# Will this change to a Trainium2 kernel pass its check?

The kernel runs 3 model parts in a row (tinystar, lstm, stablelm) on the 8 cores of one Trainium2 chip. It is written with Tile and Bass and kept as a source tree under src/, which a build step joins into one file. The check builds it, runs it in the instruction-level simulator with the race detector on, and compares the outputs with a reference. The source before the change passes.

## The change

~~~diff
--- a/src/common/order.py
+++ b/src/common/order.py
@@ -47,6 +47,9 @@
     def alone(self, c, lane, *tensors):
         self.hand(lane, *tensors)
         lane.mark(lane.engine.copy(c.spark[:], c.minus_half[:]) if lane is self.act else lane.engine.engine_nop())
+    def hold(self, lane, n, *tensors):
+        self.hands.append((lane, n, tensors))
+        self.sp.engine.keepalive_nop([self.sp.engine.lower_ap(t[:]) for t in tensors])
     def early(self, lane, *tensors):
         lane.engine.clobber_nop([lane.engine.lower_ap(t[:]) for t in tensors])
     def give(self, what, lane, n=None):
--- a/src/common/warm.py
+++ b/src/common/warm.py
@@ -5,4 +5,9 @@
     if n:
         s.pe.mark(last)
         s.done(s.pe, arena.pairs[bank // 2])
+def pace(s, arena, bank, lhs, rhs, n, cycles=240):
+    for _ in range(n):
+        s.pe.wait_self()
+        s.lanes.nc.tensor.nop(cycle_cnt=cycles)
+        warm(s, arena, bank, lhs, rhs, 1)
 
--- a/src/duet.py
+++ b/src/duet.py
@@ -1,7 +1,7 @@
 from src.common import norm
 from src.common.order import Section
 from src.common.types import Act
-from src.common.warm import warm
+from src.common.warm import pace
 from src.lstm import cell, project, start, steps
 from src.stablelm import attend, heads, load, output
 class Duet:
@@ -23,11 +23,13 @@
         self.drive(0, range(4), (1,))(s)
     def columns(self, s):
         load.columns(s, self.arena, self.c, self.sl, 4)
-    def warm(self, n):
+    def pace(self, n, bank=5):
         def piece(s):
-            warm(s, self.arena, 5, self.c.ident[:], self.ls.w_back[:, 0, :], n)
+            pace(s, self.arena, bank, self.c.ident[:], self.ls.w_back[:, 0, :], n)
             s.done(s.pe, self.c.ident)
         return piece
+    def stored(self, *tensors):
+        return lambda s: s.hold(s.dve, s.stated, *tensors)
     def own_inputs(self, s):
         project.own_columns(s, self.c, self.ls, s.dve)
     def own_rows(self, *steps):
@@ -43,8 +45,6 @@
                 project.rows(s, self.arena, self.c, self.ls, n, 7, s.dve)
             project.first_rows(s, self.arena, self.ls, n, 6)
         return piece
-    def turned(self, s):
-        heads.turned(s, self.arena, self.c, self.sl)
     def own_columns(self, s):
         load.own_input(s, self.c, self.sl, self.own)
     def qkv(self, part):
@@ -72,24 +72,25 @@
     def finished(self, half):
         return lambda s: self.decode.finish(s, half)
     def pieces(self):
-        low, high = (0, 1), (2, 3)
+        low, high, y0, y1 = (0, 1), (2, 3), list(self.outputs.y0.values()), self.outputs.y1
         return (
-            (self.second_drive, self.pump(3), self.drive(1, low), self.turn(6)),
-            (self.drive(1, high), self.own_inputs, self.columns, self.pump(2), self.first_rows(0), self.drive(2, low), self.turn(2), self.decode.prepare),
-            (self.first_rows(1), self.pump(2, behind=True), self.drive(2, high), self.turn(4)),
-            (self.turned, self.qkv(0), self.qkv(1), self.rotate),
-            (self.own_columns, self.pump(4), self.queries, self.drive(3, low + high), self.scores(0), self.rows(0), self.own_rows(2)),
-            (self.pump(4), self.scores(1), self.scores(2), self.rows(1), self.weigh(0), self.weigh(1), self.rows(2), self.spread(0), self.spread(1),
-             self.own_rows(3)),
-            (self.pump(2), self.scores(3), self.rows(3), self.weigh(2), self.weigh(3), self.mixed(0), self.spread(2), self.spread(3), self.own_rows(4)),
-            (self.qkv(2), self.mixed(1), self.taken(0), self.finished(0), self.own_rows(5, 6), self.mixed(2), self.mixed(3)),
+            (self.second_drive, self.pump(3), self.drive(1, (0,)), self.pace(1), self.drive(1, (1,)), self.pace(3), self.turn(6)),
+            (self.drive(1, high), self.own_inputs, self.pump(2), self.drive(2, low), self.first_rows(0), self.columns, self.pace(3), self.turn(2)),
+            (self.first_rows(1), self.pump(2, behind=True), self.drive(2, high), self.pace(5), self.decode.prepare, self.turn(4)),
+            (self.drive(3, low), self.pace(1), self.drive(3, high), self.own_rows(2), self.stored(*y0[:2])),
+            (self.own_columns, self.pump(2), self.qkv(0), self.qkv(1), self.rotate, self.own_rows(3), self.pace(1)),
+            (self.pump(4), self.qkv(2), self.queries, self.scores(0), self.rows(0), self.scores(1), self.pace(1, 3), self.stored(*y0[2:4])),
+            (self.pump(4), self.scores(2), self.own_rows(4), self.rows(1), self.weigh(0), self.scores(3), self.weigh(1), self.rows(2), self.rows(3), self.spread(0),
+             self.spread(1), self.mixed(0)),
+            (self.weigh(2), self.weigh(3), self.own_rows(5), self.mixed(1), self.taken(0), self.finished(0), self.spread(2),
+             self.spread(3), self.own_rows(6), self.mixed(2), self.mixed(3), self.stored(*y0[4:], *y1[:2])),
         )
     def sends(self):
         ls, sl, out = self.ls, self.sl, self.outputs
         first = lambda n, *rows: [lambda: self.exchange.to_first(*(out.rows(ls, i) for i in rows), kept=[out.tokens(ls, n)])]
         store = lambda *ns: [lambda: out.store_tokens(*ns)]
-        return (first(0), first(1), [lambda: self.exchange.gather(sl.x[:], ls.first[:])], first(2) + store(0, 1), first(3), first(4, 0) + store(2, 3),
-                first(5) + [lambda: out.store_rows(0)], store(4, 5))
+        return (first(0), first(1), [lambda: self.exchange.gather(sl.x[:], ls.first[:])], first(2) + store(0, 1), first(3, 0), first(4) + store(2, 3),
+                first(5, 1), store(4, 5) + [lambda i=i: out.store_rows(i) for i in range(2)])
     def run(self, outputs):
         self.outputs = outputs
         lanes, arena, c, ls, sl = self.lanes, self.arena, self.c, self.ls, self.sl
@@ -101,12 +102,12 @@
             self.keys.turn(s, 6)
         for n, (pieces, sends) in enumerate(zip(self.pieces(), self.sends())):
             steps.run(lanes, arena, c, ls, n, self.exchange, pieces, sends, self.rows_beside if n == 2 else None)
-            if n == 2:
+            if n == 3:
                 with Section(lanes, "statistics") as s:
                     heads.statistics(s, sl)
                 norm.power(lanes, c, sl, self.exchange.cc.last_trigger)
                 with Section(lanes, "centre") as s:
-                    heads.centre(s, sl)
+                    heads.turned(s, arena, c, sl, heads.centre(s, sl))
         with Section(lanes, "mix") as s:
             self.taken(1)(s)
             self.finished(1)(s)
@@ -115,11 +116,11 @@
             self.exchange.gather(sl.mixall[half][:].rearrange("p r u b -> p r (u b)"), sl.mixt[half][:].rearrange("p u b -> p (u b)"))
         output.run(lanes, arena, sl, 0)
         output.run(lanes, arena, sl, 1)
-        rows = [outputs.rows(ls, i) for i in (1, 2, 3)]
+        rows = [outputs.rows(ls, i) for i in (2, 3)]
         last = [(sl.y2all[half][part], sl.y2[half][part], lambda r, half=half, part=part: sl.y2all[half][part, r, :], range(8))
                 for half, part in enumerate((slice(0, 64), slice(64, 128)))]
-        self.exchange.to_first(*rows, *last, settle=ls.y0[:])
-        for i in (1, 2, 3):
+        self.exchange.to_first(rows[0], last[0], rows[1], last[1], settle=ls.y0[:])
+        for i in (2, 3):
             outputs.store_rows(i)
         for half in range(2):
             outputs.store_last(sl.y2all[half], half)
--- a/src/lstm/steps.py
+++ b/src/lstm/steps.py
@@ -24,8 +24,8 @@
         cell.advance(s, arena, p, i, t, add)
         s.give(p.w_back.name, s.pe)
         s.done(s.pe, p.w_back, state, arena.pairs[i % 2])
-        s.sp.wait(s.dve, s.dve.n)
-        lanes.nc.sync.nop()
+        s.stated = s.dve.n
+        s.sp.wait(s.dve, s.stated)
         for piece in pieces:
             piece(s)
     exchange.gather(p.state[n][:], p.send[t][:])
--- a/src/outputs.py
+++ b/src/outputs.py
@@ -26,5 +26,5 @@
             self.nc.sync.dma_start(out=rows, in_=self.y1[i][:, t, :].rearrange("(r b) n -> r b n", r=8), cond=self.pid < 1)
     def store_last(self, y2, half):
         rows = slice(half * 64, half * 64 + 64)
-        self.nc.sync.dma_start(out=self.outs[2][rows, :], in_=y2[rows].rearrange("b r n -> b (r n)"), cond=self.pid < 1)
+        self.nc.scalar.dma_start(out=self.outs[2][rows, :], in_=y2[rows].rearrange("b r n -> b (r n)"), cond=self.pid < 1)
 
--- a/src/schedule.py
+++ b/src/schedule.py
@@ -33,7 +33,7 @@
         for load in loads:
             load.over(slots[slot])
     return [*first, *second[:3], w_back, w_in, h0a, h0b, b_in, w_own, *second[3:], c0, *values[:2], *keys[:12], *w_q, *keys[12:15], *w_v, *w_k,
-            keys[15], *values[2:8], *values[10:12], *w_o, *values[8:10], *values[12:]]
+            keys[15], *values[2:12], *w_o, *values[12:]]
 def run(tc, ins, outs):
     nc = tc.nc
     arena, lanes = Arena(nc), Lanes(tc, DMAS)
--- a/src/stablelm/attend.py
+++ b/src/stablelm/attend.py
@@ -14,8 +14,10 @@
             lane.wait(other, n)
     def prepare(self, s):
         for t in (self.p.qx, *self.p.px):
-            s.dve.mark(self.nc.vector.memset(t[:], 0.0))
-        s.done(s.dve, self.p.qx, *self.p.px)
+            out = t[:].rearrange("p a b c -> p (a b c)").rearrange("p (a n) -> p a n", n=2 * P)
+            zero = self.c.ones[:].unsqueeze(1).to_broadcast([P, out.shape[1], 2 * P])
+            s.act.mark(self.nc.scalar.activation(out, zero, Act.Copy, scale=0.0))
+        s.done(s.act, self.p.qx, self.c.ones, *self.p.px)
     def scores(self, s, g):
         nc, p, bank = self.nc, self.p, SCORES[g]
         s.claim(s.pe, bank, ("gates", bank // 2))
--- a/src/stablelm/heads.py
+++ b/src/stablelm/heads.py
@@ -8,13 +8,12 @@
     norm.finish_stats(s, p, EPS, p.x, norm.beside(p.x[:]))
 def centre(s, p):
     out, x = p.xn[:].rearrange("p (r n) -> p r n", n=P), norm.features(p.x[:])
-    for h in range(2):
-        norm.centre(s, out[:, 4 * h:4 * h + 4], x[:, 4 * h:4 * h + 4], p)
+    ready = [norm.centre(s, out[:, 4 * h:4 * h + 4], x[:, 4 * h:4 * h + 4], p) for h in range(2)]
     s.done(s.dve, p.mv, p.rstd, p.xn, p.x)
-def turned(s, arena, c, p):
+    return max(ready)
+def turned(s, arena, c, p, ready):
     for h, lane in enumerate((s.dve, s.act)):
-        s.claim(s.pe, 6 + h)
-        n = moves.turn(s, c, arena.bank16(6 + h), [p.xn[:, k * P:(k + 1) * P] for k in TURNED[h]])
+        n = norm.turn(s, c, 6 + h, arena.bank16(6 + h), [p.xn[:, k * P:(k + 1) * P] for k in TURNED[h]], ready)
         lane.wait(s.pe, n)
         scaled(s, lane, arena, p, h)
     s.done(s.pe, p.xn, c.ident, arena.pairs[3])
~~~

## Review

The diff adds hold, which appends to hands a lane, a count and tensors, and issues a keepalive on the sp engine. This read of src/common/order.py, the file of the first hunk, asks how hands, mark, claim, done and wait_self are built and who consumes the entries.

~~~text
$ cat -n src/common/order.py | sed -n '1,80p'
1	class Lane:
2	    def __init__(self, engine, sem):
3	        self.engine, self.sem, self.n, self.seen = engine, sem, 0, {}
4	    def mark(self, inst, by=1):
5	        inst.then_inc(self.sem, by)
6	        self.n += by
7	        return self.n
8	    def wait(self, other, n):
9	        if n > self.seen.get(other, 0):
10	            self.engine.wait_ge(other.sem, n)
11	            self.seen[other] = n
12	    def wait_self(self):
13	        self.wait(self, self.n)
14	class Lanes:
15	    def __init__(self, tc, dmas):
16	        nc = tc.nc
17	        self.tc, self.nc = tc, nc
18	        self.spare = [tc.alloc_semaphore(f"dma{i}") for i in range(dmas)]
19	        self.pe = Lane(nc.tensor, tc.alloc_semaphore("lane_pe"))
20	        self.act = Lane(nc.scalar, tc.alloc_semaphore("lane_act"))
21	        self.dve = Lane(nc.vector, tc.alloc_semaphore("lane_dve"))
22	        self.pool = Lane(nc.gpsimd, tc.alloc_semaphore("lane_pool"))
23	        self.sp = Lane(nc.sync, None)
24	        self.dmas = []
25	    def dma(self):
26	        lane = Lane(None, self.spare.pop(0))
27	        self.dmas.append(lane)
28	        return lane
29	class Section:
30	    def __init__(self, lanes, name):
31	        self.lanes, self.name, self.keys, self.credits, self.arrivals = lanes, name, {}, {}, {}
32	        self.ends, self.hands, self.banks = {}, [], {}
33	        self.pe, self.act, self.dve, self.pool, self.sp = lanes.pe, lanes.act, lanes.dve, lanes.pool, lanes.sp
34	    def _all(self):
35	        return [self.pe, self.act, self.dve, self.pool, self.sp, *self.lanes.dmas]
36	    def __enter__(self):
37	        for lane in self._all():
38	            lane.n, lane.seen = 0, {}
39	        self.guard = self.lanes.tc.tile_critical(name=self.name, done=self.keys)
40	        self.guard.__enter__()
41	        return self
42	    def done(self, lane, *tensors):
43	        self.banks.update({(lane, t.name): (lane.n, t) for t in tensors if t.name.startswith("banks")})
44	        self.ends.setdefault(lane, {}).update((t.name, t) for t in tensors if not t.name.startswith("banks"))
45	    def hand(self, lane, *tensors, skip=0):
46	        self.hands.append((lane, lane.n + skip, tensors))
47	    def alone(self, c, lane, *tensors):
48	        self.hand(lane, *tensors)
49	        lane.mark(lane.engine.copy(c.spark[:], c.minus_half[:]) if lane is self.act else lane.engine.engine_nop())
50	    def early(self, lane, *tensors):
51	        lane.engine.clobber_nop([lane.engine.lower_ap(t[:]) for t in tensors])
52	    def give(self, what, lane, n=None):
53	        self.credits.setdefault(what, []).append((lane, lane.n if n is None else n))
54	    def claim(self, lane, *what):
55	        for one in what:
56	            for other, n in self.credits.pop(one, ()):
57	                lane.wait(other, n)
58	    def arrived(self, lane, tensor):
59	        for dma, n in self.arrivals.get(tensor.name, ()):
60	            lane.wait(dma, n)
61	    def load(self, lane, out, in_, *tensors, engine=None, run=None):
62	        cap = {"max_dma_last_dim": run} if run else {}
63	        n = lane.mark((engine or self.lanes.nc.sync).dma_start(out=out, in_=in_, **cap), 16)
64	        if tensors:
65	            self.done(lane, *tensors)
66	        return n
67	    def __exit__(self, *args):
68	        if args[0] is None:
69	            for (lane, _), (n, bank) in self.banks.items():
70	                self.keys.setdefault((lane.sem, n), []).append(bank[:])
71	            for lane, n, tensors in self.hands:
72	                self.keys.setdefault((lane.sem, min(n, lane.n)), []).extend(t[:] for t in tensors)
73	            for lane in self._all():
74	                if lane.n:
75	                    self.keys.setdefault((lane.sem, lane.n), []).extend(t[:] for t in self.ends.get(lane, {}).values())
76	        return self.guard.__exit__(*args)
~~~

Order.py shows mark increments per instruction, wait skips counts already seen, and claim waits only on credits that give recorded. Hands become done keys at count n, capped at the lane's last count. The diff's pace calls wait_self, nop and warm in src/common/warm.py. This read asks what warm writes, whether it claims a bank, and what it marks.

~~~text
$ cat -n src/common/warm.py | sed -n '1,7p'
1	def warm(s, arena, bank, lhs, rhs, n):
2	    s.claim(s.pe, bank)
3	    for _ in range(n):
4	        last = s.lanes.nc.tensor.matmul(arena.bank(bank), lhsT=lhs, rhs=rhs, start=True, stop=True)
5	    if n:
6	        s.pe.mark(last)
7	        s.done(s.pe, arena.pairs[bank // 2])
~~~

The diff reorders pieces in src/duet.py and puts pace with bank 5 or bank 3 between them. This read of src/duet.py asks what the drive, turn, qkv and own_rows pieces call, and in what order they stood before.

~~~text
$ cat -n src/duet.py | sed -n '1,80p'
1	from src.common import norm
2	from src.common.order import Section
3	from src.common.types import Act
4	from src.common.warm import warm
5	from src.lstm import cell, project, start, steps
6	from src.stablelm import attend, heads, load, output
7	class Duet:
8	    def __init__(self, lanes, arena, c, ls, sl, keys, stream, exchange, ins, vectors):
9	        self.lanes, self.arena, self.c, self.ls, self.sl, self.stream, self.exchange = lanes, arena, c, ls, sl, stream, exchange
10	        self.keys, self.decode = keys, attend.Decode(lanes.nc, arena, c, sl)
11	        self.own, self.vectors, self.ins = lanes.dma(), vectors, ins
12	    def turn(self, n):
13	        return lambda s: self.keys.turn(s, n)
14	    def pump(self, n, behind=False):
15	        def piece(s):
16	            if behind:
17	                s.sp.wait(s.dve, s.dve.n)
18	            self.stream.pump(s, n)
19	        return piece
20	    def drive(self, i, quarters, step=(0, 1)):
21	        return lambda s: cell.drive(s, self.arena, self.c, self.ls, i, quarters, step)
22	    def second_drive(self, s):
23	        self.drive(0, range(4), (1,))(s)
24	    def columns(self, s):
25	        load.columns(s, self.arena, self.c, self.sl, 4)
26	    def warm(self, n):
27	        def piece(s):
28	            warm(s, self.arena, 5, self.c.ident[:], self.ls.w_back[:, 0, :], n)
29	            s.done(s.pe, self.c.ident)
30	        return piece
31	    def own_inputs(self, s):
32	        project.own_columns(s, self.c, self.ls, s.dve)
33	    def own_rows(self, *steps):
34	        def piece(s):
35	            for n in steps:
36	                project.rows(s, self.arena, self.c, self.ls, n, 7, s.act)
37	        return piece
38	    def rows_beside(self, s):
39	        project.rows(s, self.arena, self.c, self.ls, 1, 7, s.dve)
40	    def first_rows(self, n):
41	        def piece(s):
42	            if n == 0:
43	                project.rows(s, self.arena, self.c, self.ls, n, 7, s.dve)
44	            project.first_rows(s, self.arena, self.ls, n, 6)
45	        return piece
46	    def turned(self, s):
47	        heads.turned(s, self.arena, self.c, self.sl)
48	    def own_columns(self, s):
49	        load.own_input(s, self.c, self.sl, self.own)
50	    def qkv(self, part):
51	        return lambda s: heads.project(s, self.arena, self.c, self.sl, part)
52	    def rotate(self, s):
53	        heads.rotate(s, self.sl)
54	    def queries(self, s):
55	        heads.spread(s, self.arena, self.c, self.sl, self.decode)
56	    def scores(self, g):
57	        return lambda s: self.decode.scores(s, g)
58	    def rows(self, *groups):
59	        return lambda s: self.decode.rows(s, *groups)
60	    def weigh(self, g):
61	        return lambda s: self.decode.weigh(s, g)
62	    def spread(self, g):
63	        return lambda s: self.decode.spread(s, g)
64	    def mixed(self, g):
65	        return lambda s: self.decode.mix(s, g)
66	    def taken(self, half):
67	        def piece(s):
68	            self.decode.take(s, 2 * half)
69	            self.decode.take(s, 2 * half + 1)
70	            self.decode.new_weights(s, half)
71	        return piece
72	    def finished(self, half):
73	        return lambda s: self.decode.finish(s, half)
74	    def pieces(self):
75	        low, high = (0, 1), (2, 3)
76	        return (
77	            (self.second_drive, self.pump(3), self.drive(1, low), self.turn(6)),
78	            (self.drive(1, high), self.own_inputs, self.columns, self.pump(2), self.first_rows(0), self.drive(2, low), self.turn(2), self.decode.prepare),
79	            (self.first_rows(1), self.pump(2, behind=True), self.drive(2, high), self.turn(4)),
80	            (self.turned, self.qkv(0), self.qkv(1), self.rotate),
~~~

The diff drops sync.nop in src/lstm/steps.py and sets s.stated there. This read of that file asks what stands between cell.advance and the pieces, which bank pairs the step holds, and where the sends are issued.

~~~text
$ cat -n src/lstm/steps.py | sed -n '1,60p'
1	from src.common.order import Section
2	from src.common.warm import warm
3	from src.lstm import cell
4	from src.lstm.config import OUT
5	def run(lanes, arena, c, p, n, exchange, pieces, after, beside=None):
6	    i, t = divmod(n, 2)
7	    with Section(lanes, f"step{n}") as s:
8	        s.early(s.pe, arena.pairs[i % 2])
9	        s.early(s.act, p.gate, p.prod, arena.pairs[i % 2])
10	        s.early(s.dve, p.gate, p.prod, *p.cell, p.send[t])
11	        state = p.state[n - 1] if n else p.h0t
12	        if n == 0:
13	            for q in cell.ORDER:
14	                cell.back(s, arena, p, 0, 0, q, state)
15	            warm(s, arena, 4, c.ident[:], p.w_back[:, 0, :], 8)
16	            s.done(s.pe, c.ident)
17	        def add(q):
18	            if q == OUT and beside:
19	                beside(s)
20	            if n == 0:
21	                cell.drive(s, arena, c, p, 0, (q,), (0,))
22	                return s.pe.n
23	            return s.pe.mark(cell.back(s, arena, p, i, t, q, state))
24	        cell.advance(s, arena, p, i, t, add)
25	        s.give(p.w_back.name, s.pe)
26	        s.done(s.pe, p.w_back, state, arena.pairs[i % 2])
27	        s.sp.wait(s.dve, s.dve.n)
28	        lanes.nc.sync.nop()
29	        for piece in pieces:
30	            piece(s)
31	    exchange.gather(p.state[n][:], p.send[t][:])
32	    for piece in after:
33	        piece()
~~~

Warm writes a whole bank with start and claims just the bank name; steps.py gives w_back at line 25 before pieces, while pace reads w_back on pe later. Section entry resets counts. This read of src/lstm/cell.py, which steps.py and duet.py call, asks which banks drive, back and advance write and what lanes read them.

~~~text
$ cat -n src/lstm/cell.py | sed -n '1,75p'
1	from src.common.types import P, Act, Alu
2	from src.lstm.config import CELL, FORGET, FT, IN, KT, OUT, SEQS
3	ORDER = (FORGET, IN, CELL, OUT)
4	def gate(arena, i, t, q):
5	    bank = t if q in (FORGET, CELL) else 1 - t
6	    return arena.bank(2 * (i % 2) + bank)[:, q * SEQS:(q + 1) * SEQS]
7	def fold(s, p):
8	    both = p.w_in[:, 0:2, :]
9	    s.dve.mark(s.lanes.nc.vector.tensor_tensor(both, both, p.w_in[:, FT:KT, :], Alu.add))
10	    s.hand(s.dve, p.w_in)
11	def drive(s, arena, c, p, i, quarters, steps=(0, 1)):
12	    nc = s.lanes.nc
13	    s.claim(s.pe, ("gates", i % 2))
14	    for q in quarters:
15	        for t in steps:
16	            out = gate(arena, i, t, q)
17	            for k in range(FT):
18	                nc.tensor.matmul(out, lhsT=p.w_in[:, k, q * P:(q + 1) * P], rhs=p.inputs(2 * i + t, k), start=i > 0 and q == IN and k == 0, stop=False,
19	                                 skip_group_check=True)
20	            last = nc.tensor.matmul(out, lhsT=p.b_in[:, q * P:(q + 1) * P], rhs=c.ones[:, 0:SEQS], start=False, stop=False, skip_group_check=True)
21	    s.pe.mark(last)
22	    s.done(s.pe, p.w_in, p.b_in, *(p.xt[min(2 * i + t, 1)] for t in steps), c.ones, arena.pairs[i % 2])
23	def back(s, arena, p, i, t, q, state):
24	    for k in range(KT):
25	        last = s.lanes.nc.tensor.matmul(gate(arena, i, t, q), lhsT=p.w_back[:, k, q * P:(q + 1) * P], rhs=state[:, k, :],
26	                                        start=i + t == 0 and q in (FORGET, IN) and k == 0, stop=k == KT - 1, skip_group_check=True)
27	    return last
28	def advance(s, arena, p, i, t, add):
29	    nc = s.lanes.nc
30	    old, new = p.cell[t], p.cell[1 - t]
31	    over = {CELL: FORGET, OUT: IN}
32	    read = {}
33	    for q in ORDER:
34	        if q in over:
35	            s.pe.wait(s.act, read[over[q]])
36	        s.act.wait(s.pe, add(q))
37	        read[q] = s.act.mark(nc.scalar.activation(p.gate[:, q, :], gate(arena, i, t, q), Act.Tanh, scale=1.0 if q == CELL else 0.5))
38	        if q == FORGET:
39	            s.dve.wait(s.act, read[q])
40	            s.dve.mark(nc.vector.scalar_tensor_tensor(p.prod[:, 1, :], p.gate[:, q, :], 1.0, old[:], Alu.add, Alu.mult))
41	        if q == CELL:
42	            s.dve.wait(s.act, read[q])
43	            s.dve.mark(nc.vector.scalar_tensor_tensor(p.prod[:, 0, :], p.gate[:, IN, :], 1.0, p.gate[:, q, :], Alu.add, Alu.mult))
44	            s.dve.wait_self()
45	            summed = s.dve.mark(nc.vector.tensor_tensor(p.prod[:, 1, :], p.prod[:, 0, :], p.prod[:, 1, :], Alu.add))
46	    s.give(("gates", i % 2), s.act)
47	    s.done(s.act, arena.pairs[i % 2])
48	    s.act.wait(s.dve, summed)
49	    n = s.act.mark(nc.scalar.activation(p.prod[:, 0, :], p.prod[:, 1, :], Act.Tanh, scale=0.5))
50	    s.dve.wait(s.act, read[OUT])
51	    s.dve.mark(nc.vector.tensor_scalar(p.gate[:, OUT, :], p.gate[:, OUT, :], 0.5, 0.5, Alu.mult, Alu.add))
52	    s.dve.wait_self()
53	    s.dve.mark(nc.vector.tensor_scalar(new[:], p.prod[:, 1, :], 0.5, None, Alu.mult))
54	    s.dve.wait(s.act, n)
55	    s.hand(s.act, p.gate, p.prod)
56	    s.dve.mark(nc.vector.tensor_tensor(p.send[t][:], p.gate[:, OUT, :], p.prod[:, 0, :], Alu.mult))
57	    s.hand(s.dve, p.send[t])
58	    s.hand(s.dve, p.gate, p.prod, *p.cell, skip=1)
~~~

Pace in the diff reads w_back and writes banks 5 and 3. This grep over src asks who else names w_back, the bank pairs, bank16, claims, gives, hand or alone.

~~~text
$ grep -rnE 'w_back|\.claim\(|\.give\(|pairs\[|bank16\(|\.hand\(|\.alone\(' src
src/duet.py:28:            warm(s, self.arena, 5, self.c.ident[:], self.ls.w_back[:, 0, :], n)
src/tinystar/start.py:23:    ps = arena.bank16(6)[:, 0:2 * P]
src/tinystar/start.py:27:    s.done(s.act, p.maskt, arena.pairs[3])
src/tinystar/start.py:28:    s.done(s.pe, arena.pairs[3])
src/tinystar/start.py:59:        s.done(s.pe, arena.pairs[2], c.ident)
src/tinystar/start.py:60:        s.done(s.dve, arena.pairs[2])
src/tinystar/project.py:18:    ends = [norm.turn(s, c, 6 + h, arena.bank16(6 + h), [p.xn[:, k::KT] for k in ks], ready) for h, (_, ks) in enumerate(halves)]
src/tinystar/project.py:24:        ps = arena.bank16(6 + h)
src/tinystar/project.py:40:    s.hand(s.dve, p.kv)
src/tinystar/project.py:41:    s.done(s.dve, arena.pairs[0])
src/tinystar/project.py:42:    s.done(s.pe, p.wkv[l], arena.pairs[0])
src/tinystar/project.py:47:        s.claim(s.pe, bank)
src/tinystar/project.py:58:            s.give(bank, lane)
src/tinystar/project.py:59:            s.done(lane, arena.pairs[bank // 2])
src/tinystar/project.py:78:        s.claim(s.pe, 5)
src/tinystar/ffn.py:23:    s.done(s.pe, arena.pairs[1])
src/tinystar/ffn.py:32:            s.done(s.dve, arena.pairs[1])
src/tinystar/ffn.py:34:            s.hand(s.act, p.x32)
src/tinystar/ffn.py:35:            s.done(s.act, arena.pairs[1])
src/tinystar/ffn.py:39:            s.done(lane, arena.pairs[1])
src/tinystar/ffn.py:71:        s.hand(lane, p.part)
src/tinystar/ffn.py:89:            s.hand(lane, p.ht)
src/tinystar/ffn.py:90:        s.done(s.dve, p.mv, p.rstd, p.xn, p.vec[l], p.x32, pairs[3])
src/tinystar/ffn.py:91:        s.done(s.act, p.vec[l], pairs[3])
src/tinystar/ffn.py:93:        s.done(s.pe, p.xn, c.ident, pairs[3], ups[0])
src/tinystar/ffn.py:102:        s.hand(s.act, p.hid)
src/tinystar/ffn.py:105:        s.done(s.act, p.vec[l], pairs[0], pairs[2], pairs[3])
src/tinystar/ffn.py:106:        s.done(s.dve, pairs[3])
src/tinystar/ffn.py:114:        s.done(s.pe, pairs[1])
src/tinystar/attend.py:29:        s, p, high, ps = self.s, self.p, slice(E, P), self.arena.bank16(5)
src/tinystar/attend.py:37:        self.claim(bank, *([bank + 1] if m > 1 else []))
src/tinystar/attend.py:58:        self.claim(3)
src/tinystar/attend.py:70:        self.claim(bank)
src/tinystar/attend.py:91:            self.claim(bank)
src/tinystar/attend.py:110:        ps = self.arena.bank16(3)[0:E, 0:4 * P]
src/tinystar/attend.py:112:        self.claim(3)
src/tinystar/attend.py:158:                    a.claim(bank)
src/tinystar/load.py:33:    ps = arena.bank16(bank)[:, 0:n]
src/tinystar/load.py:39:    s.give(bank, s.dve, s.dve.mark(nc.vector.tensor_copy(p.vec[l][:, B_KV:B_KV + 1], ps[:, HEADS:n])))
src/schedule.py:31:    w_back, w_in, h0a, h0b, c0, b_in, w_own = lstm_load.loads(ins, c, ls)
(143 lines in all)
~~~

Cell.py line 6 puts gates of i=3 in banks 2 and 3, and lines 18-20 leave the drive sums unfinished there; the grep was cut before src/stablelm. pace(1, 3) in step 5 follows drive(3) in step 3. This grep asks where SCORES and the other stablelm banks lie, and which claim them.

~~~text
$ grep -rnE 'SCORES|MIXED|bank\(|bank16\(|claim\(|give\(|pairs\[|^[A-Z_, ]+ = ' src/stablelm
src/stablelm/config.py:1:BATCH, D, HEADS, E, PAST = 128, 2048, 4, 64, 128
src/stablelm/config.py:2:HALF = D // 2
src/stablelm/config.py:3:KT = D // 128
src/stablelm/config.py:4:OWN = HEADS * E
src/stablelm/config.py:5:RUN = 4 * E
src/stablelm/config.py:6:GROUPS, PER = 4, 32
src/stablelm/config.py:7:CHUNK = 8
src/stablelm/config.py:8:PARTS = PER // CHUNK
src/stablelm/config.py:9:ROT = 8
src/stablelm/config.py:10:EPS = 1e-6
src/stablelm/config.py:11:SCALE = 0.125
src/stablelm/output.py:8:        ps, pair = arena.bank(2 + 2 * half)[rows, 0:OWN], arena.pairs[1 + half]
src/stablelm/plan.py:4:KB = 1024
src/stablelm/plan.py:5:VALUES = (("ring", 45 * KB), ("ring", 18 * KB), ("ring", 27 * KB), ("ring", 36 * KB), ("raw", 0), ("ring", 0), ("keys", 0), ("keys", 8 * KB))
src/stablelm/attend.py:5:SCORES = MIX = (4, 5, 0, 1)
src/stablelm/attend.py:20:        nc, p, bank = self.nc, self.p, SCORES[g]
src/stablelm/attend.py:21:        s.claim(s.pe, bank, ("gates", bank // 2))
src/stablelm/attend.py:22:        ps = self.arena.bank(bank)[:, 0:P].rearrange("p (h b) -> p h b", b=PER)
src/stablelm/attend.py:24:            s.claim(s.pe, ("turned", keys.name))
src/stablelm/attend.py:34:            s.give(keys.name, s.pe)
src/stablelm/attend.py:35:        s.done(s.pe, p.qx, self.arena.pairs[bank // 2], *p.keys[PARTS * g:PARTS * (g + 1)])
src/stablelm/attend.py:37:        return self.arena.bank(SCORES[g])[:, P:2 * P]
src/stablelm/attend.py:42:            counts.append(moves.copy(s, s.act, p.scores[:, g, :], self.arena.bank(SCORES[g])[:, 0:P]))
src/stablelm/attend.py:43:            s.done(s.act, p.scores, self.arena.pairs[SCORES[g] // 2])
src/stablelm/attend.py:48:            s.done(s.pe, p.scores, self.arena.pairs[SCORES[g] // 2], self.c.ident32)
src/stablelm/attend.py:50:        nc, p, pair = self.nc, self.p, self.arena.pairs[SCORES[g] // 2]
src/stablelm/attend.py:59:        s.give(SCORES[g], s.act)
src/stablelm/attend.py:87:        s.claim(s.pe, bank)
src/stablelm/attend.py:89:        ps = self.arena.bank(bank)[:, 0:8 * PER]
src/stablelm/attend.py:98:        s.done(s.pe, p.px[g], self.arena.pairs[bank // 2], *p.values[PARTS * g:PARTS * (g + 1)])
src/stablelm/attend.py:100:        p, pair = self.p, self.arena.pairs[MIX[g] // 2]
src/stablelm/attend.py:101:        src = self.arena.bank(MIX[g])[:, 0:8 * PER].rearrange("p (b h s) -> p s h b", h=HEADS, s=2)
src/stablelm/attend.py:107:            s.give(MIX[g], lane)
src/stablelm/attend.py:114:        s.claim(s.pe, 6)
src/stablelm/attend.py:115:        s.give(6, s.dve, regroup(s, self.p, self.arena.bank(6), self.p.stat[:, 5, :], self.p.stat[:, 6, :], half, rows))
src/stablelm/attend.py:121:        s.claim(s.pe, 2 + half)
src/stablelm/attend.py:122:        ps = self.arena.bank(2 + half)[rows, 0:OWN]
src/stablelm/attend.py:126:        s.done(s.pe, self.arena.pairs[1])
src/stablelm/attend.py:129:        s.claim(s.dve, "qkv")
src/stablelm/attend.py:135:        s.done(s.dve, self.arena.pairs[1])
(74 lines in all)
~~~

This grep over src/lstm asks for the values of SEQS, FORGET, IN, CELL and OUT.

~~~text
$ grep -rnE 'SEQS|w_back|^[A-Z_, ]+ = |bank\(|claim\(|give\(|pairs\[' src/lstm
src/lstm/config.py:1:STEPS, SEQS, HID = 8, 96, 1024
src/lstm/config.py:2:KT = HID // 128
src/lstm/config.py:3:FT = 6
src/lstm/config.py:4:FIRST_I, PER = 32, 12
src/lstm/config.py:5:IN, FORGET, CELL, OUT = range(4)
src/lstm/config.py:6:AHEAD = (1, STEPS - 1)
src/lstm/start.py:4:from src.lstm.config import AHEAD, FIRST_I, KT, PER, SEQS
src/lstm/start.py:14:        s.done(lane, arena.pairs[3])
src/lstm/start.py:17:    s.done(s.pe, p.y0, c.ident, arena.pairs[3])
src/lstm/start.py:26:    n = moves.turn(s, c, ps, [p.h0[k // 4][:, k % 4 * P:(k % 4 + 1) * P] for k in range(KT)], slice(0, SEQS))
src/lstm/start.py:29:    moves.copy_after(s, s.dve, by_core(p.h0t[:]), natural(ps[:, 0:KT * SEQS]), (s.pe, n))
src/lstm/start.py:32:    n = s.pe.mark(nc.tensor.transpose(ps[:, 0:SEQS], p.c0[:], c.ident[0:SEQS, 0:SEQS]))
src/lstm/start.py:33:    moves.copy_after(s, s.act, by_core(p.cell[0][:].unsqueeze(1)), natural(ps[:, 0:SEQS]), (s.pe, n))
src/lstm/start.py:35:    s.done(s.pe, *p.h0, p.c0, c.ident, arena.pairs[2])
src/lstm/start.py:36:    s.done(s.dve, arena.pairs[2])
src/lstm/start.py:37:    s.done(s.act, p.cell[0], arena.pairs[2])
src/lstm/project.py:5:from src.lstm.config import AHEAD, FT, KT, PER, SEQS
src/lstm/project.py:6:FIRST = (slice(0, SEQS), slice(SEQS, P))
src/lstm/project.py:13:    lane.mark(copy(p.natural[:].rearrange("p (b r) -> p r b", r=8), c.ident[0:SEQS, 0:SEQS].rearrange("p (r b) -> p r b", r=8)))
src/lstm/project.py:14:    s.give(p.xown.name, lane)
src/lstm/project.py:18:    ps = arena.bank(bank)[0:SEQS, 0:P]
src/lstm/project.py:19:    s.claim(s.pe, bank, p.xown.name)
src/lstm/project.py:23:    k = s.pe.mark(nc.tensor.matmul(ps, lhsT=c.ones[:, 0:SEQS], rhs=p.b_in[:, 4 * P:], start=False, stop=True))
src/lstm/project.py:24:    s.done(s.pe, p.w_own, p.state[n], p.xown, p.b_in, c.ident, c.ones, arena.pairs[bank // 2])
src/lstm/project.py:26:    s.give(bank, lane, k)
src/lstm/project.py:27:    s.give(("rows", n), lane, k)
src/lstm/project.py:29:    s.done(lane, arena.pairs[bank // 2])
src/lstm/project.py:32:    ps = arena.bank(bank)[part, 0:P]
src/lstm/project.py:33:    s.claim(s.pe, bank, ("rows", n))
src/lstm/project.py:36:    s.give(bank, s.dve, moves.copy_after(s, s.dve, features(out), ps, (s.pe, n)))
src/lstm/project.py:40:    s.done(s.pe, p.natural, arena.pairs[bank // 2])
src/lstm/project.py:42:    s.done(s.dve, arena.pairs[bank // 2])
src/lstm/cell.py:2:from src.lstm.config import CELL, FORGET, FT, IN, KT, OUT, SEQS
src/lstm/cell.py:3:ORDER = (FORGET, IN, CELL, OUT)
src/lstm/cell.py:6:    return arena.bank(2 * (i % 2) + bank)[:, q * SEQS:(q + 1) * SEQS]
src/lstm/cell.py:13:    s.claim(s.pe, ("gates", i % 2))
src/lstm/cell.py:20:            last = nc.tensor.matmul(out, lhsT=p.b_in[:, q * P:(q + 1) * P], rhs=c.ones[:, 0:SEQS], start=False, stop=False, skip_group_check=True)
src/lstm/cell.py:22:    s.done(s.pe, p.w_in, p.b_in, *(p.xt[min(2 * i + t, 1)] for t in steps), c.ones, arena.pairs[i % 2])
src/lstm/cell.py:25:        last = s.lanes.nc.tensor.matmul(gate(arena, i, t, q), lhsT=p.w_back[:, k, q * P:(q + 1) * P], rhs=state[:, k, :],
src/lstm/cell.py:46:    s.give(("gates", i % 2), s.act)
(60 lines in all)
~~~

Warm calls matmul without skip_group_check, unlike drive. This grep in lib/concourse asks where the simulator handles skip_group_check, and what a start matmul over an open sum does, an error or a plain overwrite.

~~~text
$ grep -rnE 'skip_group_check|pending_group|accumulation group|zero_region|pending_zero' lib/concourse
(library or docs, not printed)
~~~

Attend.py line 5 puts SCORES in banks 4, 5, 0 and 1; config.py line 5 makes IN gate 0. The lib/ matches of this grep were a kernel, stubs and a comment in numerics/pe.py, so the error question stays open. This grep asks how wide arena.bank and w_back are, from their definitions.

~~~text
$ grep -rnE 'def bank|def bank16|banks|self\.w_back|w_back =|pairs =|\.drive\(|ident =' src
src/duet.py:21:        return lambda s: cell.drive(s, self.arena, self.c, self.ls, i, quarters, step)
src/duet.py:23:        self.drive(0, range(4), (1,))(s)
src/duet.py:77:            (self.second_drive, self.pump(3), self.drive(1, low), self.turn(6)),
src/duet.py:78:            (self.drive(1, high), self.own_inputs, self.columns, self.pump(2), self.first_rows(0), self.drive(2, low), self.turn(2), self.decode.prepare),
src/duet.py:79:            (self.first_rows(1), self.pump(2, behind=True), self.drive(2, high), self.turn(4)),
src/duet.py:81:            (self.own_columns, self.pump(4), self.queries, self.drive(3, low + high), self.scores(0), self.rows(0), self.own_rows(2)),
src/tinystar/ffn.py:15:def bank(arena, h):
src/tinystar/ffn.py:73:    pairs = arena.pairs
src/tinystar/attend.py:16:    def claim(self, *banks):
src/tinystar/attend.py:17:        for bank in banks:
src/tinystar/attend.py:111:        out, ident = ps.rearrange("p (h m i) -> p m h i", h=PER, i=ROWS), self.c.ident[:].rearrange("p (h i) -> p h i", i=ROWS)
src/common/arena.py:28:        self.pairs = [nc.alloc_psum_tensor(f"banks{2 * i}{2 * i + 1}", [P, 1024], F32) for i in range(4)]
src/common/arena.py:34:    def bank(self, i, n=1):
src/common/arena.py:37:    def bank16(self, i, n=1):
src/common/order.py:32:        self.ends, self.hands, self.banks = {}, [], {}
src/common/order.py:43:        self.banks.update({(lane, t.name): (lane.n, t) for t in tensors if t.name.startswith("banks")})
src/common/order.py:44:        self.ends.setdefault(lane, {}).update((t.name, t) for t in tensors if not t.name.startswith("banks"))
src/common/order.py:69:            for (lane, _), (n, bank) in self.banks.items():
src/common/consts.py:8:        self.ident = region.take("ident", [P, P], BF16)
src/lstm/plan.py:30:        self.w_back = raw.take("ls_w_back", [P, KT, 4 * P], BF16)
src/lstm/steps.py:21:                cell.drive(s, arena, c, p, 0, (q,), (0,))
~~~

The diff moves qkv, turned, centre and statistics, which live in src/stablelm/heads.py. This read asks which banks they use and whether they avoid banks 2 and 3 while the early drive(3) sums wait there.

~~~text
$ cat -n src/stablelm/heads.py | sed -n '1,75p'
1	from src.common import moves, norm
2	from src.common.types import P, Alu, Axis
3	from src.stablelm.config import BATCH, E, EPS, GROUPS, HEADS, KT, OWN, PER, ROT
4	TURNED = (range(0, 5), range(5, 8))
5	def twice(h):
6	    return (*TURNED[h], *(8 + k for k in TURNED[h]))
7	def statistics(s, p):
8	    norm.finish_stats(s, p, EPS, p.x, norm.beside(p.x[:]))
9	def centre(s, p):
10	    out, x = p.xn[:].rearrange("p (r n) -> p r n", n=P), norm.features(p.x[:])
11	    for h in range(2):
12	        norm.centre(s, out[:, 4 * h:4 * h + 4], x[:, 4 * h:4 * h + 4], p)
13	    s.done(s.dve, p.mv, p.rstd, p.xn, p.x)
14	def turned(s, arena, c, p):
15	    for h, lane in enumerate((s.dve, s.act)):
16	        s.claim(s.pe, 6 + h)
17	        n = moves.turn(s, c, arena.bank16(6 + h), [p.xn[:, k * P:(k + 1) * P] for k in TURNED[h]])
18	        lane.wait(s.pe, n)
19	        scaled(s, lane, arena, p, h)
20	    s.done(s.pe, p.xn, c.ident, arena.pairs[3])
21	def scaled(s, lane, arena, p, h):
22	    ps = arena.bank16(6 + h)
23	    for k in twice(h):
24	        i = k % 8 - TURNED[h][0]
25	        norm.scale(s, lane, p.ht[:, k, :], ps[:, i * P:(i + 1) * P], p.vec[:, k:k + 1], p.vec[:, KT + k:KT + k + 1])
26	    s.give(6 + h, lane)
27	    s.give(("ht", h), lane)
28	    s.done(lane, p.ht, p.vec, arena.pairs[3])
29	def project(s, arena, c, p, n):
30	    nc = s.lanes.nc
31	    bank, cols = 6 + n % 2, slice(n * OWN, (n + 1) * OWN)
32	    s.claim(s.pe, bank)
33	    ps = arena.bank(bank)[:, 0:OWN]
34	    for h in range(2):
35	        s.claim(s.pe, ("ht", h))
36	        for k in twice(h):
37	            nc.tensor.matmul(ps, lhsT=p.ht[:, k, :], rhs=p.w[n][:, k, :], start=k == 0, stop=False)
38	    k = s.pe.mark(nc.tensor.matmul(ps, lhsT=c.ones[:, 0:P], rhs=p.bias[:, cols], start=False, stop=True))
39	    s.give(p.w[n].name, s.pe, k)
40	    lane = s.dve if n % 2 else s.act
41	    s.give(bank, lane, moves.copy_after(s, lane, p.qkv[:, cols], ps, (s.pe, k)))
42	    s.give("qkv", lane)
43	    s.hand(s.pe, p.ht)
44	    s.done(s.pe, p.w[n], p.bias, c.ones, arena.pairs[3])
45	    s.done(lane, p.qkv, arena.pairs[3])
46	def rotate(s, p):
47	    nc = s.lanes.nc
48	    x = p.qkv[:, 0:2 * OWN].rearrange("p (h t r) -> p h t r", h=2 * HEADS, r=ROT)[:, :, 0:2, :]
49	    a, b = (p.rot[:, i, :].rearrange("p (h t r) -> p h t r", t=2, r=ROT) for i in range(2))
50	    s.claim(s.dve, "qkv")
51	    s.dve.wait_self()
52	    s.dve.mark(nc.vector.tensor_tensor(a, x, p.cs[:, 0:2, :].unsqueeze(1).to_broadcast([P, 2 * HEADS, 2, ROT]), Alu.mult))
53	    for t in range(2):
54	        one = p.cs[:, 2 + t:3 + t, :].to_broadcast([P, 2 * HEADS, ROT])
55	        s.dve.mark(nc.vector.tensor_tensor(b[:, :, t, :], x[:, :, 1 - t, :], one, Alu.mult))
56	    s.dve.wait_self()
57	    n = s.dve.mark(nc.vector.tensor_tensor(x, a, b, Alu.add))
58	    s.dve.wait_self()
59	    q, k = p.qkv[:, 0:OWN], p.qkv[:, OWN:2 * OWN]
60	    s.dve.mark(nc.vector.tensor_tensor(k, q, k, Alu.mult))
61	    s.dve.wait_self()
62	    s.dve.mark(nc.vector.tensor_reduce(p.stat[:, 7, :], k.rearrange("p (h e) -> p h e", e=E), axis=Axis.X, op=Alu.add))
63	    moves.copy_after(s, s.act, p.qd[:], q, (s.dve, n))
64	    s.done(s.dve, p.qkv, p.rot, p.cs, p.stat)
65	    s.done(s.act, p.qkv, p.qd)
66	def regroup(s, p, ps, values, out, picks, rows=slice(0, P)):
67	    nc, n = s.lanes.nc, rows.stop - rows.start
68	    spread = p.conv[:, picks, 0:n].rearrange("p (c j) -> p c j", j=PER)
69	    cols = n // PER
70	    first = rows.start // PER
71	    wide = values[:, first:first + cols].unsqueeze(2).to_broadcast([P, cols, PER])
72	    k = s.dve.mark(nc.vector.tensor_tensor(spread, wide, p.place[:].unsqueeze(1).to_broadcast([P, cols, PER]), Alu.mult))
73	    s.pe.wait(s.dve, k)
74	    k = s.pe.mark(nc.tensor.matmul(ps[rows, 0:GROUPS], lhsT=p.conv[:, picks, 0:n], rhs=p.quarter[:], start=True, stop=True))
75	    k = moves.copy_after(s, s.dve, out[rows], ps[rows, 0:GROUPS], (s.pe, k))
~~~

W_back is 4*P wide per slice by plan.py line 30, and heads.project and turned use banks 6 and 7, so those moves avoid banks 2 and 3. This read of src/common/arena.py lines 20 to 42 asks whether arena.bank(3) is the upper half of pairs[1], and how many columns it returns.

~~~text
$ cat -n src/common/arena.py | sed -n '20,42p'
20	        self.at += -(-size // 32) * 32
21	        assert self.at <= self.end, f"{name} ends {self.at - self.end} bytes behind region {self.name}"
22	        return self.arena.place(name, shape, dtype, at)
23	class Arena:
24	    def __init__(self, nc):
25	        self.nc = nc
26	        self.base = -(-nc.sbuf_base // 32) * 32
27	        self.slab = nc.alloc_sbuf_tensor("arena", [P, END + 32], U8)
28	        self.pairs = [nc.alloc_psum_tensor(f"banks{2 * i}{2 * i + 1}", [P, 1024], F32) for i in range(4)]
29	    def place(self, name, shape, dtype, at):
30	        return self.nc.alloc_sbuf_tensor_at(name, list(shape), dtype, offset=self.base + at)
31	    def region(self, name, skip=0):
32	        start, size = REGIONS[name]
33	        return Region(self, name, start + skip, size - skip)
34	    def bank(self, i, n=1):
35	        first = i % 2 * 512
36	        return self.pairs[i // 2][:, first:first + 512 * n]
37	    def bank16(self, i, n=1):
38	        return self.bank(i, n).bitcast(BF16)
~~~

Arena.py lines 34-36 answer it: bank(3) is columns 512 to 1023 of pairs[1], all 512 columns, the bank in which cell.gate places i=3 sums. The width matches w_back at 4*P. One remaining question is what the check reports on the changed kernel.

## Verdict

1. The change moves drive(3) from step 4, where it was one piece, to step 3, where it is two, and adds pace(1, 3) to step 5. 2. cell.py line 6 puts the gates of i=3 in banks 2 and 3; lines 18-20 leave their input and bias sums there with stop=False until steps 6 and 7. 3. In step 5, i is 2, so the cell uses banks 0 and 1. Pace calls warm, which claims the number 3 but not ("gates", 1), and credits are per section. warm.py line 4 then writes arena.bank(3), 512 columns (arena.py 34-36), with start=True; w_back is 4*P wide (plan.py 30). 4. The 4*96 gate columns of bank 3 are replaced by w_back rows. In steps 6 and 7, cell.py line 26 has start=False for i=3 and adds the recurrent product to them: FORGET and CELL of step 7, IN and OUT of step 6. No later drive(3) stands in the changed pieces. 5. Drive, pace and back are on pe in order, so no race guards or reports this; the values are finite. 6. Qkv and turned use banks 6 and 7 (heads.py 16-17, 31), scores 4, 5, 0, 1 (attend.py 5), so they leave banks 2 and 3 alone. 7. Open: the hold counts, the keepalive without sync.nop, prepare on act, the values order, the new sends, pace's late read of w_back, and whether the simulator objects to a start over an open sum. The overwrite weighs most: wrong values.

Forecast: wrong values.

## The check

~~~text
tile_stack_tinystar_lstm_stablelm.py: 35 modules, 1747 lines
Relative error of output 0 in the simulator: 4.566e-03
Relative error of output 1 in the simulator: 1.085e-01
Relative error of output 2 in the simulator: 5.971e-03
E   AssertionError: relative error 1.084754e-01 > 2e-2 in output 1
E   assert 0.10847539119069609 < 0.02
1 failed
~~~

## Finding the cause

Output 1 alone misses its bound, at 0.108 against 0.02, which agrees with lost i=3 gate sums in bank 3. The diff sends pace(1, 3) after scores(1), which holds bank 5. This read asks what heads.spread, the queries piece of the same step, does with banks 6 and 7 and which credits it gives.

~~~text
$ cat -n src/stablelm/heads.py | sed -n '66,110p'
66	    nc, n = s.lanes.nc, rows.stop - rows.start
67	    spread = p.conv[:, picks, 0:n].rearrange("p (c j) -> p c j", j=PER)
68	    cols = n // PER
69	    first = rows.start // PER
70	    wide = values[:, first:first + cols].unsqueeze(2).to_broadcast([P, cols, PER])
71	    k = s.dve.mark(nc.vector.tensor_tensor(spread, wide, p.place[:].unsqueeze(1).to_broadcast([P, cols, PER]), Alu.mult))
72	    s.pe.wait(s.dve, k)
73	    k = s.pe.mark(nc.tensor.matmul(ps[rows, 0:GROUPS], lhsT=p.conv[:, picks, 0:n], rhs=p.quarter[:], start=True, stop=True))
74	    k = moves.copy_after(s, s.dve, out[rows], ps[rows, 0:GROUPS], (s.pe, k))
75	    s.done(s.pe, p.conv, p.quarter)
76	    s.done(s.dve, p.conv, p.place, p.stat)
77	    return k
78	def spread(s, arena, c, p, decode):
79	    ps = arena.bank16(6)[:, 0:2 * P]
80	    s.claim(s.pe, 6)
81	    n = moves.turn(s, c, ps, [p.qd[:, t::2] for t in range(2)])
82	    for h, lane in enumerate((s.dve, s.act, s.dve, s.act)):
83	        rows = slice(h * PER, (h + 1) * PER)
84	        src = ps[rows].rearrange("p (t b) -> p t b", b=BATCH)
85	        s.give(6, lane, moves.copy_after(s, lane, p.qx[rows, :, h, :], src, (s.pe, n)))
86	        decode.note(s, lane, "queries")
87	        s.done(lane, p.qx, arena.pairs[3])
88	    s.claim(s.pe, 7)
89	    s.give(7, s.dve, regroup(s, p, arena.bank(7), p.stat[:, 7, :], p.stat[:, 0, :], 0))
90	    s.done(s.pe, p.qd, c.ident, arena.pairs[3])
~~~

Scores, rows and their credits decide which bank is free at the point of pace in step 5. This read of src/stablelm/attend.py asks which bank each of them writes, and which lane reads it after.

~~~text
$ cat -n src/stablelm/attend.py | sed -n '1,75p'
1	from src.common import moves
2	from src.common.types import P, Act, Alu, Axis
3	from src.stablelm.config import CHUNK, E, HEADS, OWN, PARTS, PER, SCALE
4	from src.stablelm.heads import regroup
5	SCORES = MIX = (4, 5, 0, 1)
6	class Decode:
7	    def __init__(self, nc, arena, c, p):
8	        self.nc, self.arena, self.c, self.p = nc, arena, c, p
9	        self.counts = {}
10	    def note(self, s, lane, *key):
11	        self.counts.setdefault((s, *key), []).append((lane, lane.n))
12	    def follow(self, s, lane, *key):
13	        for other, n in self.counts.get((s, *key), ()):
14	            lane.wait(other, n)
15	    def prepare(self, s):
16	        for t in (self.p.qx, *self.p.px):
17	            out = t[:].rearrange("p a b c -> p (a b c)").rearrange("p (a n) -> p a n", n=2 * P)
18	            zero = self.c.ones[:].unsqueeze(1).to_broadcast([P, out.shape[1], 2 * P])
19	            s.act.mark(self.nc.scalar.activation(out, zero, Act.Copy, scale=0.0))
20	        s.done(s.act, self.p.qx, self.c.ones, *self.p.px)
21	    def scores(self, s, g):
22	        nc, p, bank = self.nc, self.p, SCORES[g]
23	        s.claim(s.pe, bank, ("gates", bank // 2))
24	        ps = self.arena.bank(bank)[:, 0:P].rearrange("p (h b) -> p h b", b=PER)
25	        for keys in p.keys[PARTS * g:PARTS * (g + 1)]:
26	            s.claim(s.pe, ("turned", keys.name))
27	        self.follow(s, s.pe, "queries")
28	        for b in range(g * PER, (g + 1) * PER):
29	            keys = p.keys[b // CHUNK]
30	            for t in range(2):
31	                last = nc.tensor.matmul(ps[:, :, b % PER], lhsT=keys[:, b % CHUNK, :, t], rhs=p.qx[:, t, :, b], start=b % PER + t == 0,
32	                                        stop=b % PER + t == PER, skip_group_check=True)
33	        s.pe.mark(last)
34	        self.note(s, s.pe, "scored", g)
35	        for keys in p.keys[PARTS * g:PARTS * (g + 1)]:
36	            s.give(keys.name, s.pe)
37	        s.done(s.pe, p.qx, self.arena.pairs[bank // 2], *p.keys[PARTS * g:PARTS * (g + 1)])
38	    def turned_scores(self, g):
39	        return self.arena.bank(SCORES[g])[:, P:2 * P]
40	    def rows(self, s, *groups):
41	        p, counts = self.p, []
42	        for g in groups:
43	            self.follow(s, s.act, "scored", g)
44	            counts.append(moves.copy(s, s.act, p.scores[:, g, :], self.arena.bank(SCORES[g])[:, 0:P]))
45	            s.done(s.act, p.scores, self.arena.pairs[SCORES[g] // 2])
46	        for g, n in zip(groups, counts):
47	            s.pe.wait(s.act, n)
48	            s.pe.mark(self.nc.tensor.transpose(self.turned_scores(g), p.scores[:, g, :], self.c.ident32[:]))
49	            self.note(s, s.pe, "rows", g)
50	            s.done(s.pe, p.scores, self.arena.pairs[SCORES[g] // 2], self.c.ident32)
51	    def weigh(self, s, g):
52	        nc, p, pair = self.nc, self.p, self.arena.pairs[SCORES[g] // 2]
53	        col = lambda i: p.stat[:, i, g:g + 1]
54	        self.follow(s, s.dve, "rows", g)
55	        s.dve.mark(nc.vector.reduce_max(col(1), self.turned_scores(g), axis=Axis.X))
56	        s.dve.wait_self()
57	        n = s.dve.mark(nc.vector.tensor_scalar(col(1), col(1), col(0), -SCALE, Alu.max, Alu.mult))
58	        s.act.wait(s.dve, n)
59	        s.act.mark(nc.scalar.activation(p.weights[:, g, :], self.turned_scores(g), Act.Exp, bias=col(1), scale=SCALE, accum_out=col(3)))
60	        s.act.mark(nc.scalar.activation(col(2), col(0), Act.Exp, bias=col(1), scale=SCALE))
61	        s.give(SCORES[g], s.act)
62	        self.note(s, s.act, "weighed", g)
63	        s.done(s.dve, p.stat, pair)
64	        s.done(s.act, p.stat, p.weights, pair)
65	    def spread(self, s, g):
66	        nc, p = self.nc, self.p
67	        col = lambda i: p.stat[:, i, g:g + 1]
68	        self.follow(s, s.dve, "weighed", g)
69	        s.dve.mark(nc.vector.tensor_tensor(col(4), col(3), col(2), Alu.add))
70	        s.dve.wait_self()
71	        s.dve.mark(nc.vector.reciprocal(col(4), col(4)))
72	        s.dve.wait_self()
73	        s.dve.mark(nc.vector.tensor_scalar(p.weights[:, g, :], p.weights[:, g, :], col(4), None, Alu.mult))
74	        s.dve.mark(nc.vector.tensor_tensor(col(5), col(2), col(4), Alu.mult))
75	        s.dve.wait_self()
~~~

This grep over src/duet.py asks for the lines that call pace, with their step order, and for every drive piece.

~~~text
$ grep -rnE 'pace|drive\(' src/duet.py
4:from src.common.warm import pace
20:    def drive(self, i, quarters, step=(0, 1)):
21:        return lambda s: cell.drive(s, self.arena, self.c, self.ls, i, quarters, step)
22:    def second_drive(self, s):
23:        self.drive(0, range(4), (1,))(s)
26:    def pace(self, n, bank=5):
28:            pace(s, self.arena, bank, self.c.ident[:], self.ls.w_back[:, 0, :], n)
77:            (self.second_drive, self.pump(3), self.drive(1, (0,)), self.pace(1), self.drive(1, (1,)), self.pace(3), self.turn(6)),
78:            (self.drive(1, high), self.own_inputs, self.pump(2), self.drive(2, low), self.first_rows(0), self.columns, self.pace(3), self.turn(2)),
79:            (self.first_rows(1), self.pump(2, behind=True), self.drive(2, high), self.pace(5), self.decode.prepare, self.turn(4)),
80:            (self.drive(3, low), self.pace(1), self.drive(3, high), self.own_rows(2), self.stored(*y0[:2])),
81:            (self.own_columns, self.pump(2), self.qkv(0), self.qkv(1), self.rotate, self.own_rows(3), self.pace(1)),
82:            (self.pump(4), self.qkv(2), self.queries, self.scores(0), self.rows(0), self.scores(1), self.pace(1, 3), self.stored(*y0[2:4])),
~~~

Heads.spread lines 88-89 write bank 7 in step 5 and give it back with the count of the dve copy. Attend.py line 5 keeps banks 4 and 5 in use for scores 0 and 1. Does the check pass with pace on bank 7, whose credit warm then claims?

The message names output 1, relative error 0.108 against 0.02; the other two outputs stay below 0.006. The changed step 3 runs drive(3) on duet.py line 80, which leaves input and bias sums in banks 2 and 3 (cell.py lines 6 and 18-20). In step 5, duet.py line 82 runs pace(1, 3). It calls warm, which claims just the number 3 and writes all 512 columns of bank 3 with start=True. The sums for FORGET and CELL of step 7 and for IN and OUT of step 6 are lost. cell.py line 26 then adds the recurrent product to leftover w_back rows, without start. The matmuls are in order on pe and no value is NaN, so the error shows in the final comparison. The line that set it off is duet.py line 82.

~~~diff
--- a/src/duet.py
+++ b/src/duet.py
@@ -79,7 +79,7 @@
             (self.first_rows(1), self.pump(2, behind=True), self.drive(2, high), self.pace(5), self.decode.prepare, self.turn(4)),
             (self.drive(3, low), self.pace(1), self.drive(3, high), self.own_rows(2), self.stored(*y0[:2])),
             (self.own_columns, self.pump(2), self.qkv(0), self.qkv(1), self.rotate, self.own_rows(3), self.pace(1)),
-            (self.pump(4), self.qkv(2), self.queries, self.scores(0), self.rows(0), self.scores(1), self.pace(1, 3), self.stored(*y0[2:4])),
+            (self.pump(4), self.qkv(2), self.queries, self.scores(0), self.rows(0), self.scores(1), self.pace(1, 7), self.stored(*y0[2:4])),
             (self.pump(4), self.scores(2), self.own_rows(4), self.rows(1), self.weigh(0), self.scores(3), self.weigh(1), self.rows(2), self.rows(3), self.spread(0),
              self.spread(1), self.mixed(0)),
             (self.weigh(2), self.weigh(3), self.own_rows(5), self.mixed(1), self.taken(0), self.finished(0), self.spread(2),
~~~

The check likely passes: the i=3 sums stay in bank 3 until steps 6 and 7, output 1 falls to an error of a few thousandths, and the claim on bank 7 orders the pace matmul after the dve copy of regroup. Outputs 0 and 2 should stay as they are.

~~~text
tile_stack_tinystar_lstm_stablelm.py: 35 modules, 1747 lines
Relative error of output 0 in the simulator: 4.566e-03
Relative error of output 1 in the simulator: 4.888e-03
Relative error of output 2 in the simulator: 5.971e-03
1 passed
~~~

## Why

In the changed kernel, step 3 runs drive(3), which leaves the input and bias sums of i=3 open in banks 2 and 3 (src/lstm/cell.py lines 6 and 18-20). Step 5 then ran pace(1, 3), whose warm writes all 512 columns of bank 3 with start=True and claims the number 3, not ("gates", 1). In steps 6 and 7, cell.back adds to the gate columns there without start. Output 1 came out at 0.108 against the bound 0.02. With that one argument changed from 3 to 7, and nothing else, the check passed and output 1 came to 4.888e-03.

In these runs, output 1 was wrong when a full-bank start=True matmul hit bank 3 between drive(3) and steps 6 and 7, and within its bound when none did.

Read before the verdict: src/common/order.py:1-80, src/common/warm.py:1-7, src/duet.py:1-80, src/lstm/steps.py:1-60, src/lstm/cell.py:1-75, src/stablelm/heads.py:1-75, src/common/arena.py:20-42.
